# Will this change to a Trainium2 kernel pass its check?

The kernel runs 3 model parts in a row (switch, bloom560, glmedge) on the 8 cores of one Trainium2 chip. It is written with Tile and Bass and kept as a source tree under src/, which a build step joins into one file. The check builds it, runs it in the instruction-level simulator with the race detector on, and compares the outputs with a reference. The source before the change passes.

## The change

~~~diff
--- a/src/bloom560/outproj.py
+++ b/src/bloom560/outproj.py
@@ -20,7 +20,7 @@
     return ticks
 def norm(k, ticks):
     nc, a, pe, v, s, dve, act = k.nc, k.a, k.pe, k.nc.vector, k.nc.scalar, k.dve, k.act
-    warm(k, 3, 5)
+    warm(k, 3, 8)
     for i, (lo, hi) in enumerate(HALVES):
         pe.wait(v, ticks[i])
         last = v.bn_stats(out=a.st2[:, i, :], in_=a.ps[:, lo:hi])
--- a/src/bloom560/sections.py
+++ b/src/bloom560/sections.py
@@ -20,7 +20,7 @@
         k.act.wait(k.nc.scalar, k.act(k.nc.scalar.activation(k.a.y0b[:, 767:768], k.a.zeros[:, 0:1], ACTF.Copy)))
         rest(k, "back")
         load.load_up(k, (2,))
-        warm(k, 4, 4)
+        warm(k, 4, 7)
         ticks = combine.combine(k)
         summed = prepare.bias_sums(k)
         front.norm(k, *ticks)
--- a/src/common/softmax.py
+++ b/src/common/softmax.py
@@ -130,6 +130,7 @@
         self.exp(n - 1)
         self.turn(n - 2)
         self.copy(n - 2)
+        warm(self.k, 1, 2)
         self.turn(n - 1, slice(0, 1))
         self.mix(n - 3)
         self.turn(n - 1, slice(1, 2))
--- a/src/switch/experts.py
+++ b/src/switch/experts.py
@@ -63,17 +63,13 @@
 def expand(k, hid, done):
     nc, a, pe, dve = k.nc, k.a, k.pe, k.dve
     dve.wait(nc.tensor, hid[FT - 1])
-    for (lo, hi), ready, banks in zip(WIDE, (done[:2], done[2:]), ((5, 6), (3, 3))):
+    for (lo, hi), ready, banks in zip(WIDE, (done[:2], done[2:]), ((5, 6), (3, 2))):
         for c, tick in ready:
             c.wait(nc.tensor, tick)
         for h in range(2):
-            out = a.bank(banks[h])[:, (hi - lo) * h * (lo > 0) : (hi - lo) * (h * (lo > 0) + 1)]
+            out = a.bank(banks[h])[:, 0 : hi - lo]
             last = chain(nc, out, ((a.expand[:, s, h, :], a.eo[:, s, lo:hi]) for s in range(2)))
-            if lo == 0:
-                eng, c, copy = (nc.vector, dve, nc.vector.tensor_copy) if h else (nc.scalar, k.act, nc.scalar.copy)
-                pe.wait(eng, pe(last))
-                c(copy(a.back[:, h, lo:hi], out))
-        if lo:
-            pe.wait(nc.scalar, pe(last))
-            k.act(nc.scalar.copy(a.back[:, :, lo:hi], a.bank(3).rearrange("p (h f) -> p h f", h=2)))
+            eng, c, copy = (nc.vector, dve, nc.vector.tensor_copy) if h else (nc.scalar, k.act, nc.scalar.copy)
+            pe.wait(eng, pe(last))
+            c(copy(a.back[:, h, lo:hi], out))
 
--- a/src/switch/sections.py
+++ b/src/switch/sections.py
@@ -135,5 +135,5 @@
         for _ in aside:
             pass
         experts.expand(k, hid, experts.down(k, hid, tail, got_down))
-        warm(k, 2, 12)
+        warm(k, 2, 14)
 
~~~

## Review

The diff raises the count of a warm call in three files, adds a warm call in src/common/softmax.py and moves an output bank in src/switch/experts.py from 3 to 2. This look reads that experts file around the hunk: who writes and reads banks 2, 3, 5 and 6 near expand, and what does done hold?

~~~text
$ cat -n src/switch/experts.py | sed -n '1,80p'
1	from src.common.columns import six
2	from src.common.kernel import ACTF, ALU, chain
3	from src.switch.config import FT, KT, SLOTS
4	from src.switch.outproj import WIDE
5	def compaction(k):
6	    nc, a, pe = k.nc, k.a, k.pe
7	    ticks = []
8	    for bank, tiles in ((2, (0, 1)), (3, (2, 3)), (4, (4,)), (7, (5,))):
9	        outs = {t: a.bank(bank)[:, 256 * (t % 2) : 256 * (t % 2) + SLOTS] for t in tiles}
10	        for t in tiles:
11	            last = chain(nc, outs[t], ((a.sent_in[:, h, t::KT], a.compact[:, h, 0:SLOTS]) for h in range(2)))
12	        on_act = bank in (2, 4)
13	        eng, c = (nc.scalar, k.act) if on_act else (nc.vector, k.dve)
14	        pe.wait(eng, pe(last))
15	        for t in tiles:
16	            scale = six(a, "switch_g_m", t)
17	            ins = nc.scalar.activation(a.hc[:, t, :], outs[t], ACTF.Copy, scale=scale) if on_act else nc.vector.tensor_scalar_mul(a.hc[:, t, :], outs[t], scale)
18	            ticks.append((c, c(ins)))
19	    return ticks
20	def gate_up(k, ready, aside):
21	    nc, a, pe, dve, v, s = k.nc, k.a, k.pe, k.dve, k.nc.vector, k.nc.scalar
22	    ticks = []
23	    def arriving():
24	        for t, (c, tick) in enumerate(ready):
25	            c.wait(nc.tensor, tick)
26	            yield a.w_e_gate[:, t, 0::FT], a.hc[:, t, :]
27	    for m in range(FT):
28	        out, cols = a.bank((6, 5, 4, 7)[m % 4]), slice(m, None, FT)
29	        if m >= 4:
30	            dve.wait(nc.tensor, ticks[m - 4])
31	        if m:
32	            chain(nc, out[:, 0:SLOTS], ((a.w_e_gate[:, t, cols], a.hc[:, t, :]) for t in range(KT)))
33	        else:
34	            for t, (w, x) in enumerate(arriving()):
35	                nc.tensor.matmul(out[:, 0:SLOTS], w, x, start=t == 0, stop=t == KT - 1)
36	        tick = pe(chain(nc, out[:, 256 : 256 + SLOTS], ((a.w_e_up[:, t, cols], a.hc[:, t, :]) for t in range(KT))))
37	        pe.wait(s, tick)
38	        if m >= 2:
39	            dve.wait(s, ticks[m - 2])
40	        k.act.wait(v, k.act(s.activation(a.relu1[:, m % 2, :], out[:, 0:SLOTS], ACTF.Relu)))
41	        ticks.append(dve(v.tensor_tensor(a.hid1[:, m, 0:SLOTS], a.relu1[:, m % 2, :], out[:, 256 : 256 + SLOTS], op=ALU.mult)))
42	        next(aside, None)
43	    return ticks
44	def down(k, hid, zeros, got):
45	    nc, a, pe = k.nc, k.a, k.pe
46	    k.pool.wait(nc.tensor, zeros)
47	    done = []
48	    for (lo, hi), low, high in zip(WIDE, (2, 3), (4, 7)):
49	        first, second = a.bank(low)[:, 0 : hi - lo], a.bank(high)[:, 0 : hi - lo]
50	        for m in range(FT):
51	            k.dve.wait(nc.tensor, hid[m])
52	            if lo == 0 and m % 4 == 0:
53	                nc.tensor.wait_ge(*got[m // 4])
54	            last = nc.tensor.matmul(first, a.hid1[:, m, 0:128], a.w_e_down[:, m, lo:hi], start=m == 0, stop=m == FT - 1)
55	        pe.wait(nc.scalar, pe(last))
56	        done.append((k.act, k.act(nc.scalar.copy(a.eo[:, 0, lo:hi], first))))
57	        for m in range(FT):
58	            part = second[64 * (m % 2) : 64 * (m % 2) + 64, :]
59	            last = nc.tensor.matmul(part, a.hid1[:, m, 128:192], a.w_e_down[:, m, lo:hi], start=m < 2, stop=m >= FT - 2)
60	        pe.wait(nc.vector, pe(last))
61	        done.append((k.dve, k.dve(nc.vector.tensor_copy(a.eo[:, 1, lo:hi], second))))
62	    return done
63	def expand(k, hid, done):
64	    nc, a, pe, dve = k.nc, k.a, k.pe, k.dve
65	    dve.wait(nc.tensor, hid[FT - 1])
66	    for (lo, hi), ready, banks in zip(WIDE, (done[:2], done[2:]), ((5, 6), (3, 3))):
67	        for c, tick in ready:
68	            c.wait(nc.tensor, tick)
69	        for h in range(2):
70	            out = a.bank(banks[h])[:, (hi - lo) * h * (lo > 0) : (hi - lo) * (h * (lo > 0) + 1)]
71	            last = chain(nc, out, ((a.expand[:, s, h, :], a.eo[:, s, lo:hi]) for s in range(2)))
72	            if lo == 0:
73	                eng, c, copy = (nc.vector, dve, nc.vector.tensor_copy) if h else (nc.scalar, k.act, nc.scalar.copy)
74	                pe.wait(eng, pe(last))
75	                c(copy(a.back[:, h, lo:hi], out))
76	        if lo:
77	            pe.wait(nc.scalar, pe(last))
78	            k.act(nc.scalar.copy(a.back[:, :, lo:hi], a.bank(3).rearrange("p (h f) -> p h f", h=2)))
~~~

Lines 48-61 show down writes banks 2, 4, 3 and 7 and copies each out; lines 8-12 show compaction in 2, 3, 4 and 7. HALVES was not shown, and WIDE comes from src/switch/outproj.py. The diff's calls of warm raise this: which arguments does warm take, and where is it called?

~~~text
$ grep -rnE 'warm|junk' src
src/bloom560/sections.py:7:from src.common.warm import touch, warm
src/bloom560/sections.py:23:        warm(k, 4, 4)
src/bloom560/sections.py:40:        warm(k, 3, 6)
src/bloom560/sections.py:60:        warm(k, 2, 4)
src/bloom560/front.py:4:from src.common.warm import warm
src/bloom560/front.py:30:    warm(k, 4, 12)
src/bloom560/outproj.py:5:from src.common.warm import warm
src/bloom560/outproj.py:23:    warm(k, 3, 5)
src/switch/sections.py:8:from src.common.warm import touch, warm
src/switch/sections.py:15:        act="ps x1all junk_s r1 colv h1t qf1 k1 v1 s1 negm1 p1 pt1 mix1b",
src/switch/sections.py:16:        dve="ps counti row16 colv x1all junk_v r1 h1t side k1 qf1 qa1 qb1 bias_a bias_b s1 negm1 pt1 rec1 nat1 mix1b",
src/switch/sections.py:23:        warm(k, 3, 12)
src/switch/sections.py:44:        warm(k, 3, 5)
src/switch/sections.py:94:        act="ps zeros junk_s rr h1",
src/switch/sections.py:111:        warm(k, 6, 2)
src/switch/sections.py:115:        warm(k, 6, 6)
src/switch/sections.py:126:        warm(k, 6, 5)
src/switch/sections.py:138:        warm(k, 2, 12)
src/switch/front.py:20:        eng, c, junk = (nc.scalar, self.k.act, a.junk_s) if i in ON_ACT else (nc.vector, self.k.dve, a.junk_v)
src/switch/front.py:24:        self.squared[eng] = c(mean_square(nc, eng, junk[:], a.x1all[:, i, :], D, a.r1[:, i : i + 1]))
src/switch/plan.py:23:    **stack(WU2 + 21_504, ("junk_v", [768], BF), ("junk_s", [768], BF)),
src/switch/outproj.py:4:from src.common.warm import warm
src/switch/outproj.py:28:        squared = act(mean_square(nc, s, a.junk_s[:, lo:hi], a.ps[:, lo:hi], D, a.rr[:, i : i + 1]))
src/switch/outproj.py:36:    warm(k, 6, 4)
src/common/norm.py:6:def mean_square(nc, engine, junk, x, n, out):
src/common/norm.py:8:        return nc.scalar.activation(junk, x, ACTF.Square, scale=n**-0.5, accum_out=out)
src/common/norm.py:10:        out=junk, in0=x, in1=x, scale=1.0 / n, scalar=0.0, op0=ALU.mult, op1=ALU.add, accum_out=out
src/common/warm.py:2:def warm(k, bank, n):
src/common/softmax.py:3:from src.common.warm import warm
src/common/softmax.py:37:            warm(k, 2 * (u % 2), 1)
src/common/softmax.py:137:        warm(self.k, 1, 1)
src/common/softmax.py:144:        warm(self.k, 1, 5)
src/glmedge/sections.py:4:from src.common.warm import touch
src/glmedge/front.py:4:from src.common.warm import touch
src/glmedge/plan.py:12:    **stack(A0 + 30_208, ("hid3", [6, 128], BF), ("gate3", [768], F32), ("x4", [8, 128], BF), ("junk3", [512], BF), end=A0 + 38_400),
~~~

The same diff names the file src/switch/sections.py, whose hunk ends with expand and warm on bank 2. This look reads that file up to the hunk: what follows or precedes expand on the engines?

~~~text
$ cat -n src/switch/sections.py | sed -n '75,140p'
75	        k.pool.wait(nc.tensor, got_w[qkv.Q])
76	        first_q = qkv.project(k, qkv.Q, 0, x)
77	        for b in range(3):
78	            x.out(1, b)
79	        queries = qkv.queries(k, 0, first_q, on_act=True)
80	        second_k = qkv.project(k, qkv.K, 1, x)
81	        k.pool.wait(nc.tensor, got_w[qkv.V])
82	        qkv.project_v(k, 0, x, range(2))
83	        k.pool.wait(nc.vector, first)
84	        own = qkv.own(k, 0, queries)
85	        keys.append(qkv.keys(k, 1, second_k, on_act=True))
86	        for ticket in got_b:
87	            nc.vector.wait_ge(*ticket)
88	        attention.Attention(k, x, ones, {0: [*keys, (k.dve, own)]}, late).run()
89	def dispatch(k):
90	    a = k.a
91	    with section(
92	        k, "switch_dispatch",
93	        pe="ps ident selg compact xo got1a got1b wo1 sel h1 zeros below mown owner mine ones split blocks nrowb six eight sloperow",
94	        act="ps zeros junk_s rr h1",
95	        dve="ps gown mown rank sel pos16 selg gall mall sums mine owner split nrow nrowb cnt row16 val compact count comb expand h1 rr colv ba2 bx2",
96	    ):
97	        rest(k, "mix1b")
98	        bloom_load.load_qkv(k)
99	        masked = route.masks(k)
100	        outproj.begin(k)
101	        touch(k, pe="wo1", act="sent", dve="h1", bank=6, spare=5)
102	        counted = route.count(k, masked)
103	        outproj.project_own(k, 0)
104	        route.sender(k, counted)
105	        outproj.project_own(k, 1)
106	        route.gated(k)
107	        ready = route.receiver(k)
108	        outproj.select(k, outproj.project_shared(k))
109	        finished(k, k.act, "sent")
110	        finished(k, k.dve, "sent")
111	        warm(k, 6, 2)
112	        rows = columns.turn_rest(k, a.bank(7)[:, 420:])
113	        route.turn(k, ready)
114	        columns.copy_rest(k, a.bank(7)[:, 420:], rows)
115	        warm(k, 6, 6)
116	def expert(k):
117	    nc, a = k.nc, k.a
118	    with section(
119	        k, "switch_experts",
120	        pe="ps sent_in compact hc w_e_gate w_e_up hid1 w_e_down expand eo zeros",
121	        act="ps zeros colv hc relu1 eo back wraw2 wqkv2",
122	        dve="ps colv cnt ncmax flag hc relu1 hid1 eo back alibi2 wqkv2 wext2",
123	        pool="hid1 alibi2",
124	    ):
125	        touch(k, pe="compact", act="hc relu1", dve="hid1", spare=5)
126	        warm(k, 6, 5)
127	        tail = k.pool(nc.gpsimd.memset(a.hid1[:, :, experts.SLOTS :], 0.0))
128	        rest(k, "sent")
129	        got_down = load.load_expert(k, "down")
130	        bloom_load.load_out_projection(k)
131	        bloom_load.load_up(k, (0, 1))
132	        ready = experts.compaction(k)
133	        aside = chain(prepare.alongside(k), route.overflow(k))
134	        hid = experts.gate_up(k, ready, aside)
135	        for _ in aside:
136	            pass
137	        experts.expand(k, hid, experts.down(k, hid, tail, got_down))
138	        warm(k, 2, 12)
~~~

Line 78 held both halves in bank 3; the new tuple puts h=1 in bank 2, copied on DVE, and line 138 calls warm on bank 2 straight after. The grep shows the signature warm(k, bank, n) at src/common/warm.py:2; its body and live banks were not shown. Which columns does it write, and does it wait?

~~~text
$ cat -n src/common/warm.py | sed -n '1,30p'
1	from src.common.kernel import ACTF
2	def warm(k, bank, n):
3	    out = k.a.bank(bank) if isinstance(bank, int) else bank
4	    for _ in range(n):
5	        k.nc.tensor.matmul(out, k.a.zeros[:, 0:128], k.a.zeros[:], start=True, stop=True)
6	def touch(k, pe="", act="", dve="", bank=7, spare=6):
7	    nc, column = k.nc, k.a.first_column
8	    for name in pe.split():
9	        nc.tensor.matmul(k.a.bank(bank)[0:1, 0:1], column(name), k.a.zeros[:, 0:1], start=True, stop=True)
10	    for names, eng, c, row in ((act, nc.scalar, k.act, 0), (dve, nc.vector, k.dve, 32)):
11	        cells = [column(name) for name in names.split()] + ([] if spare is None else [k.a.bank(spare)[row : row + 1, 0:1]])
12	        for cell in cells:
13	            rows = slice(0, 128) if cell.shape[0] == 128 else slice(row, row + 1)
14	            last = eng.activation(cell, k.a.zeros[rows, 0:1], ACTF.Copy) if eng is nc.scalar else eng.memset(cell, 0.0)
15	        c.wait(eng, c(last))
16	    return k.dve.n
~~~

WIDE gives the columns of expand at line 66 of the experts file, and warm is called with banks that a.bank resolves. This look asks for the definitions: what are WIDE and HALVES, and where is bank defined?

~~~text
$ grep -rnE 'WIDE|HALVES|def bank|def chain|def rest|def section' src
src/bloom560/mlp.py:2:from src.bloom560.outproj import HALVES
src/bloom560/mlp.py:27:    nc, a, (lo, hi) = k.nc, k.a, HALVES[half]
src/bloom560/mlp.py:44:    for half, (lo, hi) in enumerate(HALVES):
src/bloom560/mlp.py:53:    lo, hi = HALVES[half]
src/bloom560/mlp.py:57:    lo, hi = HALVES[half]
src/bloom560/mlp.py:62:    lo, hi = HALVES[half]
src/bloom560/outproj.py:6:HALVES = ((0, 512), (512, 1024))
src/bloom560/outproj.py:9:    for lo, hi in HALVES:
src/bloom560/outproj.py:16:    for lo, hi in HALVES:
src/bloom560/outproj.py:24:    for i, (lo, hi) in enumerate(HALVES):
src/switch/experts.py:4:from src.switch.outproj import WIDE
src/switch/experts.py:48:    for (lo, hi), low, high in zip(WIDE, (2, 3), (4, 7)):
src/switch/experts.py:66:    for (lo, hi), ready, banks in zip(WIDE, (done[:2], done[2:]), ((5, 6), (3, 3))):
src/switch/fallback.py:6:from src.switch.outproj import WIDE
src/switch/fallback.py:26:    for lo, hi in WIDE:
src/switch/fallback.py:35:        for lo, hi in WIDE:
src/switch/outproj.py:6:WIDE = ((0, 512), (512, 768))
src/switch/outproj.py:8:    for lo, hi in WIDE:
src/switch/outproj.py:11:    lo, hi = WIDE[i]
src/switch/outproj.py:17:    for lo, hi in WIDE:
src/switch/outproj.py:26:    for i, (lo, hi) in enumerate(WIDE):
src/switch/outproj.py:41:    for lo, hi in WIDE[::-1]:
src/switch/combine.py:1:from src.switch.outproj import WIDE
src/switch/combine.py:5:    for lo, hi in WIDE:
src/common/arena.py:31:    def bank(self, b, n=1, dtype=F32):
src/common/stream.py:28:def rest(k, name):
src/common/order.py:19:def section(k, name, **uses):
src/common/kernel.py:23:def chain(nc, out, pairs):
src/glmedge/front.py:5:from src.bloom560.outproj import HALVES
src/glmedge/front.py:19:    for lo, hi in HALVES:
src/glmedge/front.py:40:    for half, (lo, hi) in enumerate(HALVES):
src/glmedge/front.py:46:    for i, (lo, hi) in enumerate(HALVES):
~~~

The diff also adds warm(self.k, 1, 2) in src/common/softmax.py after the copy of n - 2. This look reads lines 20-99 of its body: which banks do turn, mix and copy use?

~~~text
$ cat -n src/common/softmax.py | sed -n '20,99p'
20	    def wait(self, engine, *key):
21	        counter, tick = self.t[key]
22	        counter.wait(engine, tick)
23	    def place(self, u):
24	        return self.units[u][1] % 4
25	    def mixed(self, u):
26	        return (6 + u // 4 % 2 if u < self.last else 7 - u // 4 % 2), self.place(u)
27	    def halves(self, u):
28	        n = self.units[u][2] // 128
29	        mid = (n + 1) // 2 if u == self.last else n
30	        return [(i, lo, hi, bank) for i, lo, hi, bank in ((0, 0, mid, 4 + u % 2), (1, mid, n, 0)) if lo < hi]
31	    def score(self, u):
32	        k, nc, (head, tile, n) = self.k, self.k.nc, self.units[u]
33	        if u >= 2:
34	            self.wait(nc.tensor, "max", u - 2)
35	        out = k.a.bank(2 * (u % 2), 2)
36	        if u in self.fill:
37	            warm(k, 2 * (u % 2), 1)
38	        for x in range(0, n, 512):
39	            last = nc.tensor.matmul(out[:, x : min(n, x + 512)], self.q(head, tile), self.key[:, x : min(n, x + 512)], start=True, stop=True)
40	        self.t["score", u] = k.pe, k.pe(last)
41	    def maximum(self, u):
42	        k, v, (head, tile, n) = self.k, self.k.nc.vector, self.units[u]
43	        self.wait(v, "score", u)
44	        if u >= 2:
45	            self.wait(v, "exp", u - 2, 0)
46	        self.t["max", u] = k.dve, k.dve(v.tensor_tensor_reduce(
47	            out=self.s[:, u % 2, 0:n], in0=k.a.bank(2 * (u % 2), 2)[:, 0:n], in1=self.bias(head, tile, n), scale=-1.0, scalar=3.0e38,
48	            op0=ALU.add, op1=ALU.min, accum_out=self.negm[:, u : u + 1],
49	        ))
50	    def exp(self, u):
51	        k, s = self.k, self.k.nc.scalar
52	        self.wait(s, "max", u)
53	        if u >= 2:
54	            self.wait(s, "turn", u - 2, 0)
55	        for i, lo, hi, _ in self.halves(u):
56	            x = slice(128 * lo, 128 * hi)
57	            self.t["exp", u, i] = k.act, k.act(s.activation(self.p[:, u % 2, x], self.s[:, u % 2, x], ACTF.Exp, bias=self.negm[:, u : u + 1], scale=-1.0))
58	    def turn(self, u, only=slice(None)):
59	        k, nc = self.k, self.k.nc
60	        for i, lo, hi, bank in self.halves(u)[only]:
61	            self.wait(nc.tensor, "exp", u, i)
62	            if u >= 2:
63	                self.wait(nc.tensor, *(("max", u - 1) if i else ("copy", u - 2, 0)))
64	            for j in range(lo, hi):
65	                last = nc.tensor.transpose(k.a.bank(bank, dtype=BF)[:, 128 * (j - lo) : 128 * (j - lo) + 128], self.weights(self.p[:, u % 2, :], j), k.a.ident[:])
66	            self.t["turn", u, i] = k.pe, k.pe(last)
67	    def copy(self, u):
68	        k, nc = self.k, self.k.nc
69	        on_dve = u in self.on_dve or u == self.last
70	        eng, c, copy = (nc.vector, k.dve, nc.vector.tensor_copy) if on_dve else (nc.scalar, k.act, nc.scalar.copy)
71	        for i, lo, hi, bank in self.halves(u):
72	            self.wait(eng, "turn", u, i)
73	            if u >= 2 and not i:
74	                self.wait(eng, "mix", u - 2)
75	            self.t["copy", u, i] = c, c(copy(self.pt[:, u % 2, 128 * lo : 128 * hi], k.a.bank(bank, dtype=BF)[:, 0 : 128 * (hi - lo)]))
76	    def mix(self, u):
77	        k, nc, (bank, place), taken = self.k, self.k.nc, self.mixed(u), COLUMNS[self.units[u][0]]
78	        if u % 4 == 0 and u >= 8:
79	            self.wait(nc.tensor, "sent", u - 8)
80	        if u == self.last:
81	            self.wait(nc.tensor, "sent", u - 7)
82	        out, v, n = k.a.bank(bank)[:, 128 * place : 128 * place + 65], self.values[:].rearrange("p j h e -> p j (h e)"), self.units[u][2] // 128
83	        for i, lo, hi, _ in self.halves(u):
84	            self.wait(nc.tensor, "copy", u, i)
85	            for j in range(lo, hi):
86	                last = nc.tensor.matmul(out, self.pt[:, u % 2, 128 * j : 128 * j + 128], v[:, j, taken], start=j == 0, stop=j == n - 1)
87	        self.t["mix", u] = k.pe, k.pe(last)
88	    def places(self, first, n):
89	        lo = min(self.mixed(u)[1] for u in range(first, first + n))
90	        return slice(lo, lo + n)
91	    def normalize(self, first, n):
92	        k, v, at = self.k, self.k.nc.vector, self.places(first, n)
93	        out = k.a.bank(self.mixed(first)[0]).rearrange("p (u e) -> p u e", u=4)[:, at, :]
94	        self.wait(v, "mix", first + n - 1)
95	        k.dve.wait(v, k.dve(v.reciprocal(self.rec[:, at], out[:, :, 64])))
96	        self.t["nat", first] = k.dve, k.dve(v.tensor_tensor(self.nat[:, at, :], out[:, :, 0:64], self.rec[:, at].unsqueeze(2).broadcast_to([128, n, 64]), op=ALU.mult))
97	    def send(self, first, n, on_act=False):
98	        k, nc, at, head = self.k, self.k.nc, self.places(first, n), self.units[first][0]
99	        self.wait(nc.tensor, "nat", first)
~~~

The hunk in src/common/softmax.py lies at line 130 onward, past the lines of the look before. This look reads on from there: which products precede and follow the new warm on bank 1, and what waits order them?

~~~text
$ cat -n src/common/softmax.py | sed -n '100,160p'
100	        turned = k.a.bank(self.mixed(first)[0], dtype=BF)[0:64, 0:512]
101	        for u in range(at.start, at.stop):
102	            last = nc.tensor.transpose(turned[:, 128 * u : 128 * u + 128], self.nat[:, u, :], self.back[:])
103	        eng, c = (nc.scalar, k.act) if on_act else (nc.vector, k.dve)
104	        k.pe.wait(eng, k.pe(last))
105	        for out, in_ in self.sent(first // 4, at.start, n, turned[:, 128 * at.start : 128 * at.stop], on_act):
106	            last = self.deliver(eng, head, out, in_, on_act)
107	        self.t["sent", first] = c, c(last)
108	    def deliver(self, eng, head, out, in_, on_act):
109	        return eng.copy(out, in_) if on_act else eng.tensor_copy(out, in_)
110	    def run(self, beside):
111	        n = self.last + 1
112	        for step in range(n):
113	            at = lambda place: beside[step, place]() if (step, place) in beside else None
114	            self.score(step)
115	            self.maximum(step)
116	            if step >= 1:
117	                self.exp(step - 1)
118	            at("score")
119	            if step >= 2:
120	                self.turn(step - 2)
121	                self.copy(step - 2)
122	            at("turn")
123	            if step >= 3:
124	                self.mix(step - 3)
125	            at("mix")
126	            if step % 4 == 2 and step >= 6:
127	                self.normalize(step - 6, 4)
128	            if step % 4 == 3 and step >= 7:
129	                self.send(step - 7, 4, on_act=step == n - 1)
130	        self.exp(n - 1)
131	        self.turn(n - 2)
132	        self.copy(n - 2)
133	        self.turn(n - 1, slice(0, 1))
134	        self.mix(n - 3)
135	        self.turn(n - 1, slice(1, 2))
136	        self.copy(n - 1)
137	        warm(self.k, 1, 1)
138	        self.mix(n - 2)
139	        self.normalize(n - 4, 3)
140	        self.mix(n - 1)
141	        self.send(n - 4, 3, on_act=True)
142	        self.normalize(n - 1, 1)
143	        self.send(n - 1, 1)
144	        warm(self.k, 1, 5)
~~~

Lines 4-5 of the warm file write the whole bank with no wait and no tick, and WIDE is (0, 512), (512, 768), so h=1 of the second pass reads bank 2 columns 0-255 on DVE. For the softmax hunk, line 35 picks the score's banks by the parity of u, and line 112 runs u up to n - 1: where are units and last set?

~~~text
$ grep -rnE 'units|self\.last|Softmax|softmax' src
src/bloom560/attention.py:2:from src.common.softmax import Units, spread
src/bloom560/attention.py:5:    units = [(h, i, 128 * i + 128) for h, tiles in order for i in tiles]
src/switch/attention.py:2:from src.common.softmax import Units, spread
src/switch/attention.py:5:    units = [(0, i, 1024) for i in range(8)] + [(1, i, 1024) for i in range(4)]
src/common/softmax.py:16:    units = on_dve = ()
src/common/softmax.py:19:        self.k, self.t, self.last = k, {}, len(self.units) - 1
src/common/softmax.py:24:        return self.units[u][1] % 4
src/common/softmax.py:26:        return (6 + u // 4 % 2 if u < self.last else 7 - u // 4 % 2), self.place(u)
src/common/softmax.py:28:        n = self.units[u][2] // 128
src/common/softmax.py:29:        mid = (n + 1) // 2 if u == self.last else n
src/common/softmax.py:32:        k, nc, (head, tile, n) = self.k, self.k.nc, self.units[u]
src/common/softmax.py:42:        k, v, (head, tile, n) = self.k, self.k.nc.vector, self.units[u]
src/common/softmax.py:69:        on_dve = u in self.on_dve or u == self.last
src/common/softmax.py:77:        k, nc, (bank, place), taken = self.k, self.k.nc, self.mixed(u), COLUMNS[self.units[u][0]]
src/common/softmax.py:80:        if u == self.last:
src/common/softmax.py:82:        out, v, n = k.a.bank(bank)[:, 128 * place : 128 * place + 65], self.values[:].rearrange("p j h e -> p j (h e)"), self.units[u][2] // 128
src/common/softmax.py:98:        k, nc, at, head = self.k, self.k.nc, self.places(first, n), self.units[first][0]
src/common/softmax.py:111:        n = self.last + 1
~~~

The grep pointed to def bank at src/common/arena.py:31, which the looks before did not open. Does a.bank give a whole 512-column bank at column 512 times b?

~~~text
$ cat -n src/common/arena.py | sed -n '1,60p'
1	from concourse import mybir
2	BF, F32, I32 = mybir.dt.bfloat16, mybir.dt.float32, mybir.dt.int32
3	SIZE = {BF: 2, F32: 4, I32: 4}
4	BYTES = 210_944
5	W0 = 0
6	WU2, WO2, WQ2 = 65_536, 131_072, 147_456
7	A0 = 158_208
8	C0 = 206_848
9	def nbytes(free, dtype):
10	    n = SIZE[dtype]
11	    for x in free:
12	        n *= x
13	    return n
14	class Arena:
15	    def __init__(self, tc, *plans):
16	        nc = tc.nc
17	        nc.alloc_sbuf_tensor("arena", [128, BYTES], mybir.dt.uint8)
18	        base = nc.sbuf_base - BYTES
19	        self.plan = {}
20	        for plan in plans:
21	            for name, (offset, free, dtype) in plan.items():
22	                assert name not in self.plan and offset % 32 == 0 and offset + nbytes(free, dtype) <= BYTES, name
23	                self.plan[name] = (offset, free, dtype)
24	                setattr(self, name, nc.alloc_sbuf_tensor_at(name, [128, *free], dtype, offset=base + offset))
25	        self.ps = nc.alloc_psum_tensor("ps", [128, 4096], F32)
26	    def first_column(self, name):
27	        column = getattr(self, name)[:]
28	        while len(column.shape) > 2:
29	            column = column[:, 0]
30	        return column[:, 0:1]
31	    def bank(self, b, n=1, dtype=F32):
32	        view = self.ps[:, 512 * b : 512 * (b + n)]
33	        return view if dtype == F32 else view.bitcast(dtype)
34	def stack(base, *items, end=BYTES):
35	    plan, at = {}, base
36	    for name, free, dtype in items:
37	        plan[name] = (at, free, dtype)
38	        at += -(-nbytes(free, dtype) // 32) * 32
39	    assert at <= end, (items[-1][0], at, end)
40	    return plan
~~~

The grep pointed to def chain at src/common/kernel.py:23, and expand calls pe.wait and dve through k. Does chain add any wait of the tensor engine for the DVE copy before the warm that follows expand, and what are the counters built from?

~~~text
$ cat -n src/common/kernel.py | sed -n '1,60p'
1	import concourse.bass as bass
2	from concourse import mybir
3	from src.common.arena import I32
4	from src.common.order import Counter
5	from src.common.stream import Stream
6	ALU, ACTF, AX = mybir.AluOpType, mybir.ActivationFunctionType, mybir.AxisListType
7	CORES = [list(range(8))]
8	class Kernel:
9	    def __init__(self, tc, ins, outs, arena):
10	        self.tc, self.nc, self.ins, self.outs, self.a = tc, tc.nc, ins, outs, arena
11	        nc = self.nc
12	        self.stream = Stream(tc)
13	        self.bunch = tc.alloc_semaphore("bunch")
14	        self.pool, self.pe = Counter(tc, "pool", nc.gpsimd), Counter(tc, "pe", nc.tensor)
15	        self.act, self.dve = Counter(tc, "act", nc.scalar), Counter(tc, "dve", nc.vector)
16	    def load_index(self):
17	        return self.stream.load(self.a.index, self.a.index[0:1, 0:1], self.nc.partition_id_tensor[0:1, 0:1].bitcast(I32))
18	    def find(self, engine, ticket):
19	        engine.wait_ge(*ticket)
20	        return engine.value_load(self.a.index[0:1, 0:1], min_val=0, max_val=7)
21	def src(ap, offset, *dims):
22	    return bass.AP(ap, offset, [list(d) for d in dims])
23	def chain(nc, out, pairs):
24	    pairs = list(pairs)
25	    for i, (lhsT, rhs) in enumerate(pairs):
26	        last = nc.tensor.matmul(out, lhsT, rhs, start=i == 0, stop=i == len(pairs) - 1)
27	    return last
~~~

Arena lines 31-33 give bank b columns 512b to 512b+511, and chain adds no wait; the width of zeros was not shown. Kernel lines 14-15 build pe, act and dve from Counter in src/common/order.py. Does Counter or section put any wait on the tensor engine for an earlier access?

~~~text
$ cat -n src/common/order.py | sed -n '1,60p'
1	from contextlib import contextmanager
2	class Counter:
3	    def __init__(self, tc, name, engine):
4	        self.sem, self.engine, self.n = tc.alloc_semaphore(name), engine, 0
5	        self.seen = {}
6	    def __call__(self, ins, by=1):
7	        ins.then_inc(self.sem, by)
8	        self.n += by
9	        return self.n
10	    def wait(self, engine, tick):
11	        if tick > self.seen.get(engine, 0):
12	            engine.wait_ge(self.sem, tick)
13	            self.seen[engine] = tick
14	    def reset(self):
15	        self.n, self.seen = 0, {}
16	def finished(k, counter, *names, before=0):
17	    k.early.setdefault((counter.sem, counter.n - before), []).extend(getattr(k.a, x)[:] for x in names)
18	@contextmanager
19	def section(k, name, **uses):
20	    counters = dict(pe=k.pe, act=k.act, dve=k.dve, pool=k.pool)
21	    for c in counters.values():
22	        c.reset()
23	    k.stream.reset()
24	    k.early, done = {}, {}
25	    with k.tc.tile_critical(name=name, done=done):
26	        yield
27	        for which, names in uses.items():
28	            c = counters[which]
29	            assert c.n, (name, which)
30	            done.setdefault((c.sem, c.n), []).extend(getattr(k.a, x)[:] for x in names.split())
31	        for key, tensors in (*k.early.items(), *k.stream.done.items()):
32	            done.setdefault(key, []).extend(tensors)
~~~

src/switch/attention.py:5 lists 8 + 4 = 12 units, so last is 11 and its score lies in banks 2-3; for bloom560 the list comes from order at src/bloom560/attention.py:5. What is order there, who else names bank 1, and how wide is the tile zeros?

~~~text
$ grep -rnE 'order = |order=|, order|\("zeros"|bank\(1|bank=1|beside|Attention\(|\(k, x, ones' src
src/bloom560/attention.py:3:class Attention(Units):
src/bloom560/attention.py:4:    order = [(0, range(0, 4)), (1, range(0, 4)), (0, range(4, 8)), (1, range(7, 3, -1))]
src/bloom560/attention.py:46:    Attention(k, (one, two)).run({
src/switch/sections.py:38:        sixes = columns.turn_sixes(k, a.bank(1))
src/switch/sections.py:43:        gain = columns.copy_sixes(k, a.bank(1), sixes)
src/switch/sections.py:88:        attention.Attention(k, x, ones, {0: [*keys, (k.dve, own)]}, late).run()
src/switch/attention.py:4:class Attention(Units):
src/common/constants.py:14:    ("zeros", [512], BF),
src/common/softmax.py:110:    def run(self, beside):
src/common/softmax.py:113:            at = lambda place: beside[step, place]() if (step, place) in beside else None
~~~

The 16 units of bloom560 and 12 of switch both end at an odd last; zeros is 512 wide; outside softmax, this grep shows bank(1) by name at src/switch/sections.py:38 and 43. Does the check report the unordered write of bank 2?

## Verdict

1. The change moves h=1 of expand's second pass (columns 512-767) from bank 3 to bank 2, copied on DVE, and enlarges several warm calls.
2. Bank 2, earlier use: down's first pass (experts.py:48-56) is copied on ACT as done[0], and expand waits for done[:2] on nc.tensor (67-68). The new chain may overwrite it. This use is closed.
3. Bank 2, later use: src/switch/sections.py:138 calls warm(k, 2, ...) right after expand. warm.py:3-5 writes the whole bank from the 512-wide zeros (constants.py:14), with no wait. Before, the last copy read bank 3, so bank 2 was free.
4. Now DVE waits for the pe tick of the h=1 chain and reads bank 2, columns 0-255. The tensor engine goes on after that tick to warm over the same columns. Counter (order.py:6-13) adds no wait on nc.tensor for this DVE tick. The race detector likely fires.
5. Softmax warm on bank 1: last is 11 or 15, both odd, so score(last) lies in banks 2-3. Bank 1 was read by max(last-1); exp(last-1) waits for it (softmax.py:52) and turn(last-1) waits for that exp (61). Closed for the score banks; callbacks of bloom560's beside were not opened, likely harmless.
6. The other larger counts repeat an adjacent matmul on the same bytes and raise no counter (warm.py:4-5). These are closed.
7. Step 4 weighs most: a write and a read of bank 2 that nothing orders. Values may be zeroed too, but the race detector likely reports first.

Forecast: data race.

## The check

~~~text
tile_stack_switch_bloom560_glmedge.py: 40 modules, 1953 lines
E   concourse.bass_interp.WorkerRaceCondition: Worker process crashed during simulation: 1 (exit code 1), 2 (exit code 1), 3 (exit code 1), 4 (exit code 1), 5 (exit code 1), 6 (exit code 1), 7 (exit code 1), 8 (exit code 1)
E   Worker 1 raised bass_rust.PsumBankConflict: PSUM bank conflict (core 0): DVE READ(ps) and the earlier PE WRITE(ps) both use PSUM bank 2, partitions 0-31, and nothing orders them: the earlier instruction is PE instruction #675 and engine DVE is only synchronized with PE instructions through #673. Two engines may not access one 2048-byte PSUM bank within the same 32-partition quadrant at the same time, reads included and whether or not their bytes overlap (here partitions 0-127 on PE and 0-127 on DVE): the bank is one single-ported RAM per partition and the hardware does not arbitrate. On trn2 the NEFF runs to completion and NRT reports TRAINIUM_NC_ERROR_TYPE_PSUM_COLLISION (NRT_EXEC_COMPLETED_WITH_ERR, code 1004), a colliding read can return corrupted data and a colliding Activation or DVE write is mostly dropped; measured for every pairing of a PE write, an Activation read or write and a DVE read or write in one block, clean across quadrants and across banks. Order the two with a semaphore wait, or put them on different banks. (neuron-cc's scheduler fences such pairs, in a pass c
E   Prior Instruction I-1664 :  PE Matmult out=[dt.float32@ps_set+1024:[[4096, 128], [1, 512]]] in=[dt.bfloat16@timed_kernel/zeros_104_set:[[512, 128], [1, 512]], dt.bfloat16@timed_kernel/zeros_104_set:[[512, 128], [1, 128]]] start_tensor_calc=True stop_tensor_calc=True tile_size=(128, 128) tile_position=(0, 0)  layer=timed_kernel
E   Current Instruction I-1662 : DVE TensorCopy wait:S[pe]>=89 out=[dt.bfloat16@timed_kernel/back_145_set+1280:[[1536, 128], [1, 256]]] in=[dt.float32@ps_set+1024:[[4096, 128], [1, 256]]]  update:S[dve]++1 layer=timed_kernel
E   Prior WRITE AP: PhysicalAccessPattern(ap=[[4096, 128], [1, 512]], offset=1024, dtype=dt.float32, dynamic_ap_info=None, memref='ps', memsetref='ps_set', shape_register=None, bass_ap=None)
E   Current READ AP: PhysicalAccessPattern(ap=[[4096, 128], [1, 256]], offset=1024, dtype=dt.float32, dynamic_ap_info=None, memref='ps', memsetref='ps_set', shape_register=None, bass_ap=None)
E   Prior Instruction Traceback:
E     File "test_sim_stack_switch_bloom560_glmedge.py", line 1161, in test_tile_stack_switch_bloom560_glmedge
E       _rtest()
E     File "test_sim_stack_switch_bloom560_glmedge.py", line 867, in test_tile_stack_switch_bloom560_glmedge
E       _ret = tile_stack_switch_bloom560_glmedge_kernel(tc, ins, outs)
E     File "src/main.py:32, in tile_stack_switch_bloom560_glmedge_kernel
E       schedule__run(k)
E     File "src/schedule.py:18, in schedule__run
E       switch_sections__expert(k)
E     File "src/switch/sections.py:138, in switch_sections__expert
E       common_warm__warm(k, 2, 14)
E     File "src/common/warm.py:5, in common_warm__warm
E       k.nc.tensor.matmul(out, k.a.zeros[:, 0:128], k.a.zeros[:], start=True, stop=True)
E   Current Instruction Traceback:
E     File "test_sim_stack_switch_bloom560_glmedge.py", line 1161, in test_tile_stack_switch_bloom560_glmedge
E       _rtest()
E     File "test_sim_stack_switch_bloom560_glmedge.py", line 867, in test_tile_stack_switch_bloom560_glmedge
E       _ret = tile_stack_switch_bloom560_glmedge_kernel(tc, ins, outs)
E     File "src/main.py:32, in tile_stack_switch_bloom560_glmedge_kernel
E       schedule__run(k)
E     File "src/schedule.py:18, in schedule__run
E       switch_sections__expert(k)
E     File "src/switch/sections.py:137, in switch_sections__expert
E       switch_experts__expand(k, hid, switch_experts__down(k, hid, tail, got_down))
E     File "src/switch/experts.py:74, in switch_experts__expand
E       c(copy(a.back[:, h, lo:hi], out))
E   (The other workers' errors are in this exception's `raised`, and on stderr.)
1 failed
~~~

## Finding the cause

The output shows PE matmuls of warm at src/switch/sections.py:138 colliding in bank 2 with the DVE copy of src/switch/experts.py:74. The traceback passes src/schedule.py:18. A cure may move that copy's bank or the warm's, so: which section follows expert?

~~~text
$ cat -n src/schedule.py | sed -n '1,40p'
1	from concourse import mybir
2	from src.bloom560 import sections as bloom
3	from src.common.exchange import Blocks, Rows, exchange, on_rank0, relay
4	from src.glmedge import mlp as glm_mlp
5	from src.glmedge import sections as glm
6	from src.switch import sections as switch
7	from src.switch.fallback import fallback, read_flag
8	HEADS, ROWS = "R p S t -> S p R t", "R (S j) a f -> S (R j) a f"
9	def run(k):
10	    a = k.a
11	    y0, y1 = Rows(k, [a.y0b], k.outs[0]), Rows(k, [a.y1b_0, a.y1b_1], k.outs[1])
12	    y2 = Blocks(k, glm_mlp.pieces(k), a.y2all, k.outs[2])
13	    with k.tc.manual_schedule():
14	        switch.attend(k)
15	        exchange(k, [(a.got1a[0:64], a.mix1a[0:64]), (a.got1b[64:128], a.mix1b[64:128])], rearrange=HEADS)
16	        switch.dispatch(k)
17	        exchange(k, [(a.sent_in[:], a.sent[:])], rearrange=ROWS, sizes=dict(j=16))
18	        switch.expert(k)
19	        exchange(k, [(a.back_in[:], a.back[:])], rearrange=ROWS, sizes=dict(j=16))
20	        fallback(k, read_flag(k))
21	        bloom.begin(k)
22	        quarters = enumerate((a.zall2_0, a.zall2_1, a.zall2_2, a.zall2_3))
23	        exchange(k, [(out[:].rearrange("p r k t -> p r (k t)"), a.z2t[:, b, :, :].rearrange("p k t -> p (k t)")) for b, out in quarters], repeat="R p f -> S p R f")
24	        bloom.attend(k)
25	        y0.own()
26	        exchange(k, [(a.got2[:], a.mix2[:])], rearrange=HEADS)
27	        bloom.project(k)
28	        outs = [a.h3p[:], a.prq3[0:32, :], a.pr_0[:], a.x4n[:], a.pr_1[:]]
29	        with relay(k, outs, [y0.moves()]) as to:
30	            to.swap([(a.h3p[:], a.h3t[:])])
31	            to.move(y0.moves())
32	            bloom.neighbour(k)
33	            to.swap([(a.prq3[0:32, :], a.pq3[32:64, :])])
34	            to.swap([(a.pr_0[:], a.pp_0[:])])
35	            bloom.rows(k)
36	            to.send(a.x4n[:], a.z4[1:32:2, :], repeat="R j f -> S (R j) f")
37	            to.settle()
38	            to.swap([(a.pr_1[:], a.pp_1[:])])
39	        bloom.feed(k)
40	        on_rank0(k, y0.store)
~~~

The diff's hunk in src/bloom560/sections.py holds warm(k, 4, 7) and names combine. Through which touch call and which warm does the next section reach PSUM?

~~~text
$ cat -n src/bloom560/sections.py | sed -n '1,65p'
1	from src.bloom560 import attention, front, load, mlp, outproj, prepare
2	from src.bloom560.config import FT
3	from src.common.kernel import ACTF
4	from src.common.norm import LN_EXP
5	from src.common.order import finished, section
6	from src.common.stream import rest
7	from src.common.warm import touch, warm
8	from src.glmedge import front as glm_front
9	from src.glmedge import load as glm_load
10	from src.glmedge import mlp as glm_mlp
11	from src.switch import combine
12	def begin(k):
13	    with section(
14	        k, "bloom_norm",
15	        pe="ps comb back_in ident z2 zeros vrows vquads wraw2 ba2 wext2 bx2",
16	        act="ps zeros y0b mv2 z2t",
17	        dve="ps y0b st2 mv2 z2 cols bias2",
18	    ):
19	        touch(k, pe="comb", act="z2t", dve="y0b z2")
20	        k.act.wait(k.nc.scalar, k.act(k.nc.scalar.activation(k.a.y0b[:, 767:768], k.a.zeros[:, 0:1], ACTF.Copy)))
21	        rest(k, "back")
22	        load.load_up(k, (2,))
23	        warm(k, 4, 7)
24	        ticks = combine.combine(k)
25	        summed = prepare.bias_sums(k)
26	        front.norm(k, *ticks)
27	        finished(k, k.dve, "z2t")
28	        prepare.biases(k, summed)
29	def attend(k):
30	    with section(
31	        k, "bloom_attention",
32	        pe="ps ident wqkv2 zall2_0 zall2_1 zall2_2 zall2_3 vt2 qa2 qb2 k2 p2 pt2 v2 nat2 zeros",
33	        act="ps zeros bias2 qa2 vt2 v2 s2 negm2 p2 pt2 mix2",
34	        dve="ps bias2 qa2 qb2 k2 v2 alibi2 negm2 s2 pt2 rec2 nat2 mix2",
35	        pool="pick3 sum3",
36	    ):
37	        glm_front.constants(k)
38	        touch(k, pe="wqkv2", act="qa2 vt2 v2 p2", dve="k2 qb2 s2 mix2")
39	        prepare.pad(k)
40	        warm(k, 3, 6)
41	        rest(k, "z2t")
42	        load.load_up(k, (3,))
43	        load.load_row_biases(k)
44	        load.load_down(k, range(4))
45	        glm_load.load_gate(k, range(EARLIER))
46	        attention.attention(k)
47	EARLIER = 1
48	def project(k):
49	    nc = k.nc
50	    with section(
51	        k, "bloom_outproj",
52	        pe="ps zeros ones brow2 ident y0b got2 wo2 z3 hid2 wu2_0 wu2_1 wu2_2 wu2_3 wd2_0 wd2_1",
53	        act="ps zeros mv2 shift2 z3 colv hid2 cols",
54	        dve="ps st2 mv2 shift2 z3 colv x3r brow2",
55	    ):
56	        touch(k, pe="wo2 wu2_0 wu2_1 wu2_2 wu2_3 wd2_0 wd2_1", act="hid2", dve="z3 h3t x3r")
57	        rest(k, "mix2")
58	        glm_load.load_gate(k, range(EARLIER, 8))
59	        outproj.begin(k)
60	        warm(k, 2, 4)
61	        ticks = outproj.project(k)
62	        ready = outproj.norm(k, ticks)
63	        finished(k, k.act, "h3t")
64	        finished(k, k.dve, "h3t")
65	        kept = glm_front.keep_rows(k)
~~~

The combine step is named in the diff's context, and the earlier grep named src/switch/combine.py. Which banks does it write and read, and with what waits?

~~~text
$ cat -n src/switch/combine.py | sed -n '1,40p'
1	from src.switch.outproj import WIDE
2	def combine(k):
3	    nc, a, pe = k.nc, k.a, k.pe
4	    ticks = []
5	    for lo, hi in WIDE:
6	        for h in range(2):
7	            last = nc.tensor.matmul(a.ps[:, lo:hi], a.comb[:, h, :], a.back_in[:, h, lo:hi], start=False, stop=h == 1, skip_group_check=True)
8	        ticks.append(pe(last))
9	    return ticks
~~~

Lines 133-136 of src/switch/sections.py run prepare.alongside and route.overflow beside gate_up. Which PSUM banks do these and the other parts of src/ name, so that the bank chosen for the cure is not still in use?

~~~text
$ grep -rnE 'bank\(|bank=|spare=' src
src/bloom560/mlp.py:12:        out = [a.bank(3 + m)[:, 0:128] if first else a.bank(number)[:, 128 * m : 128 * m + 128] for m in range(4)]
src/bloom560/mlp.py:28:    out = a.bank((2, 7)[half]) if side else a.ps[:, lo:hi]
src/bloom560/mlp.py:47:            out, w = a.bank(4 + half)[32 * (m % 4) : 32 * (m % 4) + 32, :], getattr(a, f"wd2_{m // 4}")
src/bloom560/mlp.py:54:    k.dve(k.nc.vector.tensor_tensor((k.a.pp_0, k.a.pp_1)[half][:], k.a.bank((2, 7)[half]), k.a.brow2[:, 1, lo:hi], op=ALU.add), by=2)
src/bloom560/front.py:24:        zt = a.bank(2 + i, dtype=BF)[:, 0:384]
src/bloom560/outproj.py:40:        zt = a.bank(bank, dtype=BF).rearrange("p (i t) -> p i t", t=128)
src/bloom560/prepare.py:38:    columns.turn(k, a.bank(7))
src/bloom560/prepare.py:40:        out = a.bank(5)[:, m : m + 1]
src/bloom560/prepare.py:49:    dve.wait(v, dve(v.tensor_copy(a.cols[:], a.bank(7).bitcast(BF)[:, 0 : columns.NT])))
src/bloom560/prepare.py:51:    dve.wait(v, dve(v.tensor_tensor(a.bias2[:, 0:3], a.bank(5)[:, 0:3], a.cols[:, at : at + 3], op=ALU.add)))
src/bloom560/qkv.py:13:        out = a.bank(self.banks[m])[:, 256 * b : 256 * b + 256].rearrange("p (r j) -> p r j", r=8)
src/bloom560/qkv.py:20:        cols, bank, head_a, head_b = slice(512 * c, 512 * c + 512), a.bank(self.banks[m]), slice(0, 64), slice(64, 128)
src/bloom560/qkv.py:37:        vt = a.bank(self.banks[TURNED], dtype=BF)[:, 0:512]
src/switch/experts.py:9:        outs = {t: a.bank(bank)[:, 256 * (t % 2) : 256 * (t % 2) + SLOTS] for t in tiles}
src/switch/experts.py:28:        out, cols = a.bank((6, 5, 4, 7)[m % 4]), slice(m, None, FT)
src/switch/experts.py:49:        first, second = a.bank(low)[:, 0 : hi - lo], a.bank(high)[:, 0 : hi - lo]
src/switch/experts.py:70:            out = a.bank(banks[h])[:, 0 : hi - lo]
src/switch/fallback.py:9:    turned = a.bank(2, dtype=BF)[:, 0:768]
src/switch/fallback.py:16:    nc, a, ins, out = k.nc, k.a, k.ins, k.a.bank(3)
src/switch/sections.py:38:        sixes = columns.turn_sixes(k, a.bank(1))
src/switch/sections.py:43:        gain = columns.copy_sixes(k, a.bank(1), sixes)
src/switch/sections.py:101:        touch(k, pe="wo1", act="sent", dve="h1", bank=6, spare=5)
src/switch/sections.py:112:        rows = columns.turn_rest(k, a.bank(7)[:, 420:])
src/switch/sections.py:114:        columns.copy_rest(k, a.bank(7)[:, 420:], rows)
src/switch/sections.py:125:        touch(k, pe="compact", act="hc relu1", dve="hid1", spare=5)
src/switch/route.py:17:    nc, a, ps = k.nc, k.a, k.a.bank(7)
src/switch/route.py:23:    nc, a, v, dve, pe, ps = k.nc, k.a, k.nc.vector, k.dve, k.pe, k.a.bank(7)
src/switch/route.py:70:    bank = a.bank(7, dtype=BF)
src/switch/front.py:46:                last = nc.tensor.transpose(a.bank(TURNED[c // 2], dtype=BF)[:, at : at + 128], a.x1all[:, i, c::KT], a.ident[:])
src/switch/front.py:54:            out, in_, g = a.h1t[:, c, 512 * n : 512 * n + 512], a.bank(TURNED[b], dtype=BF)[:, 512 * (c % 2) :][:, 0:512], six(a, "switch_g_a", c)
src/switch/qkv.py:25:        last = nc.tensor.matmul(a.bank({Q: 6, K: 2}[m] + n), heads(k, m, t), a.h1t[:, t, 512 * n : 512 * n + 512], start=t == 0, stop=t == KT - 1)
src/switch/qkv.py:28:    nc, out, in_ = k.nc, tiles(k.a.k1[:, 512 * n : 512 * n + 512]), natural(k.a.bank(2 + n))
src/switch/qkv.py:33:    nc, out, in_ = k.nc, tiles(k.a.qf1[:, 512 * n : 512 * n + 512], back=True), natural(k.a.bank(6 + n))
src/switch/qkv.py:50:            last = nc.tensor.matmul(a.bank(VALUES[n])[:, 128 * i : 128 * i + 128], a.h1t[:, t, at : at + 128], heads(k, V, t), start=t == 0, stop=t == KT - 1)
src/switch/qkv.py:56:    return k.act(s.copy(a.v1[:, 4 * n : 4 * n + 4, :, 0:64], a.bank(VALUES[n]).rearrange("p (i h c) -> p i h c", i=4, h=2)))
src/common/warm.py:3:    out = k.a.bank(bank) if isinstance(bank, int) else bank
src/common/warm.py:6:def touch(k, pe="", act="", dve="", bank=7, spare=6):
src/common/warm.py:9:        nc.tensor.matmul(k.a.bank(bank)[0:1, 0:1], column(name), k.a.zeros[:, 0:1], start=True, stop=True)
src/common/warm.py:11:        cells = [column(name) for name in names.split()] + ([] if spare is None else [k.a.bank(spare)[row : row + 1, 0:1]])
src/common/arena.py:31:    def bank(self, b, n=1, dtype=F32):
(60 lines in all)
~~~

combine writes columns 0-767, banks 0 and 1; bloom_norm calls warm on bank 4 and front.py:24 uses banks 2 upward. src/schedule.py:20 runs fallback between, and it names banks 2 and 3. If the warm moves to bank 4, does fallback touch bank 4, and where does it use bank 2?

~~~text
$ cat -n src/switch/fallback.py | sed -n '1,70p'
1	import concourse.bass as bass
2	from src.common.arena import BF
3	from src.common.columns import six
4	from src.common.kernel import ACTF, ALU, chain
5	from src.switch.config import E, FT, KT
6	from src.switch.outproj import WIDE
7	def tokens(k):
8	    nc, a = k.nc, k.a
9	    turned = a.bank(2, dtype=BF)[:, 0:768]
10	    for t in range(KT):
11	        nc.tensor.transpose(turned[:, 128 * t : 128 * t + 128], a.h1[:, t::KT], a.ident[:])
12	    for t in range(KT):
13	        nc.vector.tensor_scalar_mul(a.ft[:, t, :], turned[:, 128 * t : 128 * t + 128], six(a, "switch_g_m", t))
14	    nc.vector.memset(a.facc[:], 0.0)
15	def part(k, e, m):
16	    nc, a, ins, out = k.nc, k.a, k.ins, k.a.bank(3)
17	    columns = bass.ds(m * 128, 128)
18	    for i, name in enumerate(("gate", "up")):
19	        nc.sync.dma_start(out=a.fw[:, i, :, :], in_=ins[f"switch_w_{name}"][bass.ds(e, 1), :, columns].rearrange("e (p k) f -> p (e k) f", p=128))
20	    nc.sync.dma_start(out=a.fd[:], in_=ins["switch_w_down"][bass.ds(e, 1), columns, :].rearrange("e p f -> p (e f)"))
21	    for i in range(2):
22	        chain(nc, out[:, 128 * i : 128 * i + 128], ((a.fw[:, i, t, :], a.ft[:, t, :]) for t in range(KT)))
23	    nc.scalar.activation(a.frelu[:], out[:, 0:128], ACTF.Relu)
24	    nc.vector.tensor_tensor(a.fhid[:], a.frelu[:], out[:, 128:256], op=ALU.mult)
25	    nc.vector.tensor_copy(a.fgate[:], a.gown[:, bass.ds(e, 1)])
26	    for lo, hi in WIDE:
27	        y = a.ps[:, 2048 + lo : 2048 + hi]
28	        nc.tensor.matmul(y, a.fhid[:], a.fd[:, lo:hi], start=True, stop=True)
29	        nc.vector.scalar_tensor_tensor(a.facc[:, lo:hi], y, a.fgate[:], a.facc[:, lo:hi], op0=ALU.mult, op1=ALU.add)
30	def add(k):
31	    nc, a = k.nc, k.a
32	    nc.vector.tensor_copy(a.fterm[:, 0, :], a.facc[:])
33	    nc.vector.tensor_tensor(a.fterm[:, 1, :], a.facc[:], a.fterm[:, 0, :], op=ALU.subtract)
34	    for i in range(2):
35	        for lo, hi in WIDE:
36	            nc.tensor.matmul(a.ps[:, lo:hi], a.ident[:], a.fterm[:, i, lo:hi], start=False, stop=i == 1, skip_group_check=True)
37	    nc.vector.memset(a.comb[:], 0.0)
38	def read_flag(k):
39	    return k.nc.values_load(k.a.flag[0:1, 0:1], min_val=0, max_val=1)
40	def fallback(k, flag):
41	    with k.tc.If(flag != 0, preferred_fallthrough_block=False):
42	        tokens(k)
43	        with k.tc.For_i(0, E, 1) as e, k.tc.For_i(0, FT, 1) as m:
44	            part(k, e, m)
45	        add(k)
~~~

The bank grep stopped at 40 of 60 lines and showed bank 7 in src/switch/route.py. route.overflow runs before expand, and tiles may also be named through a.ps directly. Which lines slice a.ps, and do any of them reach columns 2048-2559 of bank 4 around expand?

~~~text
$ grep -rnE 'a\.ps\[|[^a-z_]ps\[' src
src/bloom560/mlp.py:28:    out = a.bank((2, 7)[half]) if side else a.ps[:, lo:hi]
src/bloom560/mlp.py:59:    k.dve(k.nc.vector.tensor_copy((k.a.y1b_0, k.a.y1b_1)[half][:], k.a.ps[:, lo:hi]), by=2)
src/bloom560/mlp.py:63:    return k.pe(k.nc.tensor.matmul(k.a.ps[:, lo:hi], k.a.ident[:], (k.a.pr_0, k.a.pr_1)[half][:], start=False, stop=True, skip_group_check=True))
src/bloom560/front.py:8:    v.bn_stats(out=a.st2[:, 0, :], in_=a.ps[:, 0:256])
src/bloom560/front.py:9:    two = dve(v.bn_stats(out=a.st2[:, 1, :], in_=a.ps[:, 256:512]))
src/bloom560/front.py:11:    three = act(s.copy(a.y0b[:, 512:768], a.ps[:, 512:768]))
src/bloom560/front.py:13:    rounded = act(s.copy(a.y0b[:, 0:512], a.ps[:, 0:512]))
src/bloom560/outproj.py:10:        nc.tensor.matmul(a.ps[:, lo:hi], a.ones[0:1, :], a.brow2[0:1, 0, lo:hi], start=True, stop=False, skip_group_check=True)
src/bloom560/outproj.py:12:        nc.tensor.matmul(a.ps[:, lo:hi], a.ident[:], a.y0b[:, at : at + hi - lo], start=False, stop=False, skip_group_check=True)
src/bloom560/outproj.py:18:            last = nc.tensor.matmul(a.ps[:, lo:hi], a.got2[:, r, :], a.wo2[:, r, lo:hi], start=False, stop=r == 7, skip_group_check=True)
src/bloom560/outproj.py:26:        last = v.bn_stats(out=a.st2[:, i, :], in_=a.ps[:, lo:hi])
src/bloom560/outproj.py:33:    first = dve(v.tensor_scalar(a.z3[:, 0:512], a.ps[:, 0:512], a.mv2[:, 0:1], a.mv2[:, 1:2], op0=ALU.subtract, op1=ALU.mult))
src/bloom560/outproj.py:35:    second = act(s.activation(a.z3[:, 512:1024], a.ps[:, 512:1024], ACTF.Identity, bias=a.shift2[:], scale=a.mv2[:, 1:2]))
src/switch/fallback.py:27:        y = a.ps[:, 2048 + lo : 2048 + hi]
src/switch/fallback.py:36:            nc.tensor.matmul(a.ps[:, lo:hi], a.ident[:], a.fterm[:, i, lo:hi], start=False, stop=i == 1, skip_group_check=True)
src/switch/route.py:19:    nc.tensor.matmul(ps[:, 0:8], a.below[:], a.mown[:], start=True, stop=True)
src/switch/route.py:20:    nc.tensor.matmul(ps[:, 16:17], a.owner[:].rearrange("p d j -> p (d j)"), a.mine[:, 0:1], start=True, stop=True)
src/switch/route.py:21:    return k.pe(nc.tensor.matmul(ps[0:1, 64:128], a.ones[:, 0:1], a.split[:].rearrange("p r c -> p (r c)"), start=True, stop=True))
src/switch/route.py:25:    dve(v.tensor_copy(a.nrowb[:, 0:1], ps[:, 16:17]))
src/switch/route.py:26:    v.tensor_copy(a.nrow[:, 0:1], ps[:, 16:17])
src/switch/route.py:27:    v.tensor_copy(a.cnt[0:1, :], ps[0:1, 64:128])
src/switch/route.py:28:    ranks = dve(v.scalar_tensor_tensor(a.rank[:], ps[:, 0:8], 1.0, a.mown[:], op0=ALU.add, op1=ALU.mult))
src/switch/route.py:30:    before = pe(nc.tensor.matmul(ps[:, 17:18], a.blocks[:], a.nrowb[:, 0:1], start=True, stop=True))
src/switch/route.py:39:    dve(v.tensor_copy(a.nrow[:, 1:2], ps[:, 17:18]))
src/switch/outproj.py:9:        k.nc.tensor.matmul(k.a.ps[:, lo:hi], k.a.ident[:], k.a.xo[:, lo:hi], start=True, stop=False)
src/switch/outproj.py:13:        k.nc.tensor.matmul(k.a.ps[:, lo:hi], k.a.got1a[:, r, :], k.a.wo1[:, r, lo:hi], start=False, stop=r == 7)
src/switch/outproj.py:20:            last = nc.tensor.matmul(a.ps[rows, lo:hi], a.got1b[64:128, r, :], a.wo1[64:128, r // 2, lo:hi], start=False, stop=r >= 6, skip_group_check=True)
src/switch/outproj.py:28:        squared = act(mean_square(nc, s, a.junk_s[:, lo:hi], a.ps[:, lo:hi], D, a.rr[:, i : i + 1]))
src/switch/outproj.py:39:    wide = dve(v.tensor_scalar_mul(a.h1[:, 0:512], a.ps[:, 0:512], a.rr[:, 0:1]))
src/switch/outproj.py:40:    act.wait(nc.tensor, act(s.activation(a.h1[:, 512:D], a.ps[:, 512:D], ACTF.Copy, scale=a.rr[:, 0:1])))
src/switch/outproj.py:45:            rows = a.ps[:, 1024 * (h + 1) + lo : 1024 * (h + 1) + hi]
src/switch/combine.py:7:            last = nc.tensor.matmul(a.ps[:, lo:hi], a.comb[:, h, :], a.back_in[:, h, lo:hi], start=False, stop=h == 1, skip_group_check=True)
src/common/arena.py:32:        view = self.ps[:, 512 * b : 512 * (b + n)]
src/glmedge/front.py:20:        last = v.tensor_tensor(a.x3r[0:32, lo:hi], a.ps[0:32, lo:hi], a.brow2[0:32, 1, lo:hi], op=ALU.add)
~~~

fallback.py:27 takes banks 4 and 5 and line 9 bank 2, inside the If of line 41; in it PE writes bank 4 at line 28 before DVE reads at 29. Bank 4's printed reader in expert's tail is the DVE copy at experts.py:61, whose tick expand awaits at 67-68. Does the check pass with warm on bank 4?

The message names a PSUM bank conflict on bank 2: the DVE copy at src/switch/experts.py:74 reads it, and an earlier PE matmul of warm (src/common/warm.py:5, called at src/switch/sections.py:138) writes it. The change put the h=1 half of expand's second pass in bank 2 through the tuple (3, 2) at experts.py:66; before, both halves lay in bank 3. DVE waits for the tick of the chain, instruction #673, but PE goes on to warm at once without waiting for the copy. Both touch ps columns 1024-1279. Moving the warm matmuls to bank 4 keeps the parallel copies and their count. Bank 4 was last filled by down's first pass (lines 57-59) and copied on DVE at line 61, and expand makes PE wait for that tick at 67-68.

~~~diff
--- a/src/switch/sections.py
+++ b/src/switch/sections.py
@@ -135,5 +135,5 @@
         for _ in aside:
             pass
         experts.expand(k, hid, experts.down(k, hid, tail, got_down))
-        warm(k, 2, 14)
+        warm(k, 4, 14)
 
~~~

The check likely passes: the conflict on bank 2 goes away, bank 4 has no pending reader at that point, and the outputs stay equal because the warm results are never used. The remaining doubt is the softmax warm beside bloom560's callbacks, which were not opened.

~~~text
tile_stack_switch_bloom560_glmedge.py: 40 modules, 1953 lines
Relative error of output 0 in the simulator: 4.141e-03
Relative error of output 1 in the simulator: 6.899e-03
Relative error of output 2 in the simulator: 7.873e-03
1 passed
~~~

## Why

In src/switch/experts.py the change put the h=1 chain of expand's second pass in bank 2 of ps, copied into back on DVE at line 74. That copy waits for the chain's pe tick, but the tensor engine does not wait for the copy: warm, called at src/switch/sections.py:138, writes all of bank 2. The run on the changed kernel raised PsumBankConflict for this pair. Moving only that warm to bank 4, with its count of 14 and the other edits kept, passed.

In these runs, the warm after expand failed on a bank whose last DVE copy the tensor engine had not awaited; it held on bank 2 before the change and on bank 4 after the fix, where expand had made that engine wait for down's copy out of the bank.

Read before the verdict: src/switch/experts.py:1-80, src/switch/sections.py:75-140, src/common/warm.py:1-30, src/common/softmax.py:20-99, src/common/softmax.py:100-160, src/common/arena.py:1-60, src/common/kernel.py:1-60, src/common/order.py:1-60.
